# Will this change to a Trainium2 kernel pass its check?

The kernel runs 3 model parts in a row (loftr, citri, dsdec) on the 8 cores of one Trainium2 chip. It is written with Tile and Bass and kept as a source tree under src/, which a build step joins into one file. The check builds it, runs it in the instruction-level simulator with the race detector on, and compares the outputs with a reference. The source before the change passes.

## The change

~~~diff
--- a/src/citri/conv.py
+++ b/src/citri/conv.py
@@ -21,7 +21,7 @@
         at += m
     ready = (((k.pool, n.pool + 2),), ((k.pool, n.pool + 3), (k.dve, n.dve + 1)))
     return n._replace(dve=n.dve + 1, pool=n.pool + 5), ready
-def run(k, n, ready, half):
+def run(k, n, ready):
     nc, a = k.nc, k.a
     for s, b in enumerate(ORDER):
         for sem, value in ready[s // 4] if s % 4 == 0 else ():
@@ -31,8 +31,6 @@
         if s in (2, 5, 7):
             ins.then_inc(k.pe, 1)
             n = n._replace(pe=n.pe + 1)
-        if s == 4:
-            n = half(n)
     return n
 def parts(a, i):
     out, at, m = [], 0, (3, 3, 2)[i]
--- a/src/citri/gate.py
+++ b/src/citri/gate.py
@@ -26,7 +26,7 @@
     return n._replace(pe=n.pe + 1)
 def gather(k):
     exchange.broadcast(k.tc, (k.a.e2r[:], k.a.e2s[:], exchange.GATHER))
-def excite(k, n):
+def excite(k, n, more):
     nc, a = k.nc, k.a
     nc.vector.tensor_reduce(a.sq[:, 0:1], a.e2r[:, :, SQ], AX.X, OP.add).then_inc(k.dve, 1)
     nc.scalar.wait_ge(k.dve, n.dve + 1)
@@ -35,19 +35,20 @@
     for h in range(2):
         out = a.x3f[:].rearrange("p b (q h c) -> p h b q c", q=4, h=2)[:, h]
         nc.vector.tensor_tensor(out, parts[:, h, 0], parts[:, 1 - h, 1], OP.add).then_inc(k.dve, 1)
+    n, act = more(n._replace(act=n.act + 1, dve=n.dve + 3)), n.act + 1
     stream.wait(nc.tensor, k, WEX)
-    nc.tensor.wait_ge(k.act, n.act + 1)
+    nc.tensor.wait_ge(k.act, act)
     for o in range(8):
         ins = nc.tensor.matmul(a.f32(4)[:, o:o + 1], a.wex[:, o * 128:o * 128 + 128], a.sqb[:], start=True, stop=True)
     ins.then_inc(k.pe, 1)
     nc.vector.wait_ge(k.pe, n.pe + 1)
     nc.vector.tensor_tensor(a.gl[:, 1, :], a.f32(4)[:, 0:8], a.vc2[:, VEC["b_ex"]:VEC["b_ex"] + 8], OP.add).then_inc(k.dve, 1)
-    nc.scalar.wait_ge(k.dve, n.dve + 4)
+    nc.scalar.wait_ge(k.dve, n.dve + 1)
     nc.scalar.activation(out=a.gl[:, 1, :], in_=a.gl[:, 1, :], func=AF.Tanh, scale=0.5).then_inc(k.act, 1)
     nc.scalar.preload_act_table_set("natural_log_exp_and_others")
-    nc.vector.wait_ge(k.act, n.act + 2)
+    nc.vector.wait_ge(k.act, n.act + 1)
     nc.vector.scalar_tensor_tensor(a.gl[:, 2, :], a.gl[:, 1, :], 1.0, a.gl[:, 0, :], OP.add, OP.mult).then_inc(k.dve, 1)
-    return n._replace(pe=n.pe + 1, act=n.act + 2, dve=n.dve + 5)
+    return n._replace(pe=n.pe + 1, act=n.act + 1, dve=n.dve + 2)
 def forward(k, n):
     nc, a = k.nc, k.a
     x = a.e2r[:, :, X].rearrange("p r (b c) -> p b r c", b=4)
--- a/src/citri/norm.py
+++ b/src/citri/norm.py
@@ -1,26 +1,27 @@
 from src.citri import conv
 from src.citri.config import ORDER, VEC
 from src.common import consts, norms
-def run(k, n, pe, wait, filled, more):
+def run(k, n, pe, fill):
     nc, a = k.nc, k.a
     for i, (engine, copy, sem) in enumerate(((nc.scalar, nc.scalar.copy, k.act), (nc.vector, nc.vector.tensor_copy, k.dve), (nc.scalar, nc.scalar.copy, k.act))):
         engine.wait_ge(k.pe, pe - 2 + i)
         for src, b, c, m in conv.parts(a, i):
             copy(a.ub[:, b, c], src).then_inc(sem, 1)
-    n = n._replace(act=n.act + 4, dve=n.dve + 2)
-    consts.warm(k, 2, 8)
-    nc.tensor.wait_ge(k.act, n.act)
-    nc.tensor.wait_ge(k.dve, n.dve)
+    n = u = n._replace(act=n.act + 4, dve=n.dve + 2)
+    n = fill(0, n)
+    nc.tensor.wait_ge(k.act, u.act)
+    nc.tensor.wait_ge(k.dve, u.dve)
     n = norms.mean(k, n, a.ones10[:], 2, 128, [a.ub[:, b, :] for b in range(8)], a.mu2[:])
-    n = wait(n)
-    consts.warm(k, 6, 6)
+    n = fill(1, n)
     spans = (slice(0, 3), slice(3, 6), slice(6, 8))
     n = norms.center(k, n, [(src, a.c2[:, b, c], a.mu2[:, c], m) for i in range(3) for src, b, c, m in conv.parts(a, i)],
                      [(a.c2[:, s, :], a.c2q[:, s, :], 2 * i + 2) for i, s in enumerate(spans)])
-    n = filled(n)
-    n = norms.deviation(k, n, a.ones10[:], 3, 128, [(a.c2q[:, b, :], n.act - 2 + b // 3) for b in range(8)], a.eps[:, 1:2], a.rs3[:])
-    n = more(n)
-    return norms.scale(k, n, a.c2, a.rs3[:], a.h3, 128, a.vc2, [VEC["g_a"] + b for b in ORDER])
+    squares = n.act
+    n = fill(2, n)
+    n = norms.deviation(k, n, a.ones10[:], 3, 128, [(a.c2q[:, b, :], squares - 2 + b // 3) for b in range(8)], a.eps[:, 1:2], a.rs3[:])
+    act = n.act
+    n = fill(3, n)
+    return norms.scale(k, n, act, a.c2, a.rs3[:], a.h3, 128, a.vc2, [VEC["g_a"] + b for b in ORDER])
 def bias(k, n):
     k.nc.vector.wait_ge(k.act, n.act)
     bias = k.a.vc2[:, VEC["b_a"]:VEC["b_a"] + 8].rearrange("p (h q) -> p q h", h=2)
--- a/src/citri/plan.py
+++ b/src/citri/plan.py
@@ -1,8 +1,8 @@
 WUP, WDOWN, WSQ, WEX = 5, 7, 8, 16
 DENSE = (
-    "ones10 vc2 diag wup wdown wsq vr3 vc3 csb cs turn ub mu2 c2 c2q rs3 gb2 hid2 pat qs qpad whose "
+    "ones10 vc2 diag wup wdown wsq vr3 vc3 csb cs turn ub mu2 c2 c2q rs3 pat qs qpad whose "
 )
 PAIR = (
-    "ident brow pat y0o gb2 h3p hid2 vc2 wup wdown wsq ysb psend wgate wuk wukT lat3 lat4 rot wkv wex "
+    "brow pat y0o gb2 h3 h3p hid2 vc2 wup wdown wsq ysb psend wgate latT2 lat3 lat4 rot wkv wex "
 )
 
--- a/src/common/norms.py
+++ b/src/common/norms.py
@@ -25,9 +25,9 @@
     nc.scalar.wait_ge(k.act, n.act + 1)
     nc.scalar.activation(out=rstd, in_=rstd, func=AF.Exp, scale=-0.5).then_inc(k.act, 1)
     return n._replace(pe=n.pe + 1, act=n.act + 2)
-def scale(k, n, c, rstd, out, width, vectors, gains):
+def scale(k, n, act, c, rstd, out, width, vectors, gains):
     nc = k.nc
-    nc.vector.wait_ge(k.act, n.act)
+    nc.vector.wait_ge(k.act, act)
     for b, g in enumerate(gains):
         nc.vector.scalar_tensor_tensor(out[:, b, 0:width], c[:, b, :], vectors[:, g:g + 1], rstd, OP.mult, OP.mult).then_inc(k.dve, 1)
     return n._replace(dve=n.dve + len(gains))
--- a/src/dsdec/cache.py
+++ b/src/dsdec/cache.py
@@ -1,13 +1,14 @@
 from src.common import stream
 from src.dsdec.plan import LAT, ROT, WUK
 from src.common import transposes
-def keys(k, n, bank):
-    nc, a = k.nc, k.a
-    stream.wait(nc.tensor, k, WUK)
-    transposes.turn(k, bank, ((a.wuk[:, c, h, :], h * 512 + c * 128) for h in range(2) for c in range(4))).then_inc(k.pe, 1)
-    nc.vector.wait_ge(k.pe, n.pe + 1)
-    nc.vector.tensor_copy(a.wukT[:].rearrange("p h c -> p (h c)"), a.bf(bank)).then_inc(k.dve, 1)
-    return n._replace(pe=n.pe + 1, dve=n.dve + 1)
+def turn_keys(k, n, bank):
+    stream.wait(k.nc.tensor, k, WUK)
+    transposes.turn(k, bank, ((k.a.wuk[:, c, h, :], h * 512 + c * 128) for h in range(2) for c in range(4))).then_inc(k.pe, 1)
+    return n._replace(pe=n.pe + 1)
+def copy_keys(k, n, bank, pe):
+    k.nc.vector.wait_ge(k.pe, pe)
+    k.nc.vector.tensor_copy(k.a.wukT[:].rearrange("p h c -> p (h c)"), k.a.bf(bank)).then_inc(k.dve, 1)
+    return n._replace(dve=n.dve + 1)
 def turned(k, n, first, banks):
     for i, (*pair, act, dve) in enumerate(banks):
         for h in range(2):
--- a/src/dsdec/plan.py
+++ b/src/dsdec/plan.py
@@ -1,6 +1,6 @@
 LAT, WUK, WQ, ROT, WUV, WO, WGATE, WUP, WDOWN = (4, 10, 11, 13, 14, 17), 9, 12, 15, 18, 22, 23, 24, 25
 GATE = (
-    "ident ones5 eps e2r sq sqb vc2 gl wex x3f x3 x3q xg vc3 r3 r3c ones10 wq3 wkv qn qr turn wukT rot rotT lat3 lat4 lat5 latT3 latT4 latT5 wuv0 wuv1 wuv2 wdown hid2 precv yT y0o y1T "
+    "ident ones5 eps e2r sq sqb vc2 gl wex wuk x3f x3 x3q xg vc3 r3 r3c ones10 wq3 wkv qn qr turn wukT rot rotT lat3 lat4 lat5 latT3 latT4 latT5 wuv0 wuv1 wuv2 wdown hid2 precv yT y0o y1T "
 )
 ATTEND = (
     "ones5 ident eps qall qpad kvall latn lsq newg lrs vc3 krt turn latT0 latT1 latT2 latT3 latT4 latT5 rotT newT P smx sown snew dg PT whose pn PTn lat0 lat1 lat2 lat3 lat4 lat5 ctxT wuv0 wuv1 wuv2 "
--- a/src/loftr/mlp.py
+++ b/src/loftr/mlp.py
@@ -21,7 +21,7 @@
     n = filled(n)
     n = norms.deviation(k, n, a.ones5[:], 0, NP, [(a.c1q[:, b, :], n.act - 1 + b // 2) for b in range(4)], a.eps[:, 0:1], a.rs2[:])
     consts.warm(k, 1, 16)
-    return norms.scale(k, n, a.c1, a.rs2[:], a.h2, NP, a.vc1, [VEC["g_m"] + b for b in range(4)])
+    return norms.scale(k, n, n.act, a.c1, a.rs2[:], a.h2, NP, a.vc1, [VEC["g_m"] + b for b in range(4)])
 def bias(k, n):
     k.nc.vector.wait_ge(k.act, n.act)
     k.nc.vector.tensor_copy(k.a.h2[:, :, NP:NP + 1], k.a.vc1[:, VEC["b_m"]:VEC["b_m"] + 4].unsqueeze(2)).then_inc(k.dve, 1)
--- a/src/loftr/out.py
+++ b/src/loftr/out.py
@@ -1,17 +1,19 @@
 from src.citri.config import OWN_IN
 from src.common import transposes
 C = (150, 32)
-PIECES = ((OWN_IN[0], 3, 0, 0), (C, 4, 0, 0), (OWN_IN[1], 4, 512, 32))
+PIECES = ((OWN_IN[0], 4, 0, 0), (C, 5, 0, 0), (OWN_IN[1], 5, 512, 32))
 def turn(k, n):
-    for (first, m), bank, at, _ in PIECES:
+    for i, ((first, m), bank, at, _) in enumerate(PIECES):
         ins = transposes.turn(k, bank, ((k.a.y0c[:, b, first:first + m], at + b * 128) for b in range(4)))
-    ins.then_inc(k.pe, 1)
-    return n._replace(pe=n.pe + 1)
-def copy(k, n, pe, mark):
-    k.nc.vector.wait_ge(k.pe, pe)
-    for i, ((_, m), bank, at, row) in enumerate(PIECES):
-        k.nc.vector.tensor_copy(k.a.y0r[row:row + m, min(i, 1), :], k.a.bf(bank)[:m, at:at + 512]).then_inc(mark, 1)
-    return n
+        if i != 1:
+            ins.then_inc(k.pe, 1)
+    return n._replace(pe=n.pe + 2)
+def copy(k, n, pe, pieces):
+    for i in pieces:
+        (_, m), bank, at, row = PIECES[i]
+        k.nc.scalar.wait_ge(k.pe, pe - 1 + min(i, 1))
+        k.nc.scalar.copy(k.a.y0r[row:row + m, min(i, 1), :], k.a.bf(bank)[:m, at:at + 512]).then_inc(k.act, 1)
+    return n._replace(act=n.act + len(pieces))
 def stored(k, every, out):
     own = [(out[first:first + n, :], k.a.y0r[row:row + n, t, :]) for first, n, row, t in ((96, 116, 0, 0), (0, 12, 32, 1), (1024, 32, 0, 1))]
     return own + [(out[first:last, :], every[first:last, :]) for first, last in ((212, 1024), (12, 96), (1056, 1280))]
--- a/src/loftr/plan.py
+++ b/src/loftr/plan.py
@@ -4,6 +4,6 @@
     "csb "
 )
 DENSE = (
-    "ident e0 eps edge lat0 lat1 lat2 latT0 latT1 latT2 wuk wq3 sall sn sd qT neg mixT x brow wo x1b ones5 mu1 c1 c1q rs2 h2 gb1 vc1 wmup hid1 wmdown y0c y0o "
+    "ident e0 eps edge lat0 lat1 lat2 latT0 latT1 wuk wq3 sall sn sd qT neg mixT x brow wo x1b ones5 mu1 c1 c1q rs2 h2 gb1 vc1 wmup hid1 wmdown y0c y0o "
 )
 
--- a/src/schedule.py
+++ b/src/schedule.py
@@ -43,7 +43,7 @@
     return wait, lambda n: cache.copied(k, n, b, (bank,), before[0], alone=True)
 def second(k, n):
     a = k.a
-    with section(k, "dense", "01234567", plan1.DENSE + plan2.DENSE, ("h3", 1, "h3"), ("y0r", 3, "y0r")):
+    with section(k, "dense", "01234567", plan1.DENSE + plan2.DENSE, ("h3", 1, "h3"), ("y0r", 1, "y0r")):
         stream.behind(k, 1)
         n = vectors.columns(k, n)
         n = mlp.bias(k, n)
@@ -63,30 +63,41 @@
         stream.run(k, plan3.WUK, [load3.keys(k), *(load3.cache(k, b) for b in range(1, 3)), load3.queries(k)])
         down.bias(k)
         n, ready = conv.edges(k, n)
-        n = conv.run(k, n, ready, lambda n: out.copy(k, out.turn(k, n), n.pe + 1, k.mark.y0r))
+        n = conv.run(k, n, ready)
         c = n.pe
         n = vectors.blank(k, n)
-        pe, banks = [], ((6, 7, 0, 0),)
-        def more(n):
+        pe, one, two = [], ((4, 6, n.act + 5, 0),), []
+        def fill(i, n):
             pe.append(n.pe)
-            return cache.turned(k, n, 2, banks)
-        n = norm2.run(k, n, c, *between(k, 1, (4, 5, 0, 0)), more)
+            if i == 0:
+                return out.copy(k, out.turn(k, n), n.pe + 2, (0,))
+            if i == 1:
+                return cache.turned(k, n, 1, one)
+            if i == 2:
+                n = cache.copied(k, n, 1, one, pe[1], alone=True)
+                two.append((7, 4, 0, n.dve))
+                return n
+            k.nc.scalar.preload_act_table_set("gelu_apprx_tanh_and_others")
+            return out.copy(k, cache.turned(k, n, 2, two), pe[0] + 2, (1, 2))
+        n = norm2.run(k, n, c, fill)
         k.nc.vector.wait_ge(k.dve, n.dve)
         k.nc.vector.nop().then_inc(k.mark.h3, 1)
-        n, d = cache.copied(k, n, 2, banks, pe[0]), n.dve
-        n = u = up.run(k, n, True, d)
+        k.nc.scalar.wait_ge(k.act, n.act)
+        k.nc.scalar.nop().then_inc(k.mark.y0r, 1)
         close(k, n, "dense")
     k.tc.no_sync_barrier()
-    return n, [u.act - 3 + b for b in range(4)]
-def half(k, n, free):
-    with section(k, "pair", "0123", plan2.PAIR, ("gate", 3, "e2s", "45")):
+    return n, pe[3], two
+def half(k, n, pe, two):
+    with section(k, "pair", "01237", plan2.PAIR, ("gate", 3, "e2s", "45")):
         n = vectors.pad(k, n, k.a.wgate)
-        n = cache.keys(k, n, 4)
+        dve = n.dve
+        n = cache.copied(k, n, 2, two, pe)
+        n = up.run(k, n, True, dve)
         before = n.act
         stream.behind(k, 2)
         stream.run(k, plan3.LAT[3], [load3.cache(k, 3), load3.cache(k, 4), load3.rotary(k), load2.excite(k)])
         load3.latent(k)
-        n = up.run(k, n, False, free=free, between=down.rows(k, n, before))
+        n = up.run(k, n, False, free=[before - 3 + b for b in range(4)], between=down.rows(k, n, before))
         n = n._replace(pe=n.pe + 1)
         n = gate.sums(k, n, k.mark.gate)
         m, act = n, n.act
@@ -101,7 +112,8 @@
         stream.behind(k, 3)
         stream.run(k, plan3.LAT[5], load3.third(k))
         n = down.own(k, n, range(5))
-        n = gate.excite(k, n)
+        t = cache.turn_keys(k, n, 5)
+        n = gate.excite(k, t, lambda n: cache.copy_keys(k, n, 5, t.pe))
         n = w = down.own(k, n, range(5, 8))
         spots = ((2, 3, 0, 0),)
         n = cache.turned(k, n, 3, spots)
@@ -161,10 +173,10 @@
     n = first(k)
     state.gather(k)
     stream.release(k)
-    n, free = second(k, n)
+    n, *two = second(k, n)
     pair.norm(k)
     stream.release(k)
-    n = half(k, n, free)
+    n = half(k, n, *two)
     gate.gather(k)
     stream.release(k)
     pair.parts(k, n, lambda arm: rows.arm_sends(k, arm, out.places(k, k.y0), k.far.y0, k.sent.y0), k.y0[:, :], a.y0r[:])
~~~

## Review

The change moves key and cache transposes, splits the output copies and shifts tile names between sections. What does schedule.py hold in lines 1 to 80: the helper between and the body of second?

~~~text
$ cat -n src/schedule.py | sed -n '1,80p'
1	from src.citri import conv, down, gate, pair, up
2	from src.citri import load as load2
3	from src.citri import norm as norm2
4	from src.citri import out as out2
5	from src.citri import plan as plan2
6	from src.common import consts, rows, stream
7	from src.common.kernel import START
8	from src.common.sections import close, section, solo
9	from src.dsdec import cache, context, final, latent, scores, vectors, weights
10	from src.dsdec import down as down3
11	from src.dsdec import load as load3
12	from src.dsdec import mlp as mlp3
13	from src.dsdec import oproj as oproj3
14	from src.dsdec import plan as plan3
15	from src.dsdec import query as query3
16	from src.loftr import kv, load, mlp, norm, oproj, out, query, state
17	from src.loftr import plan as plan1
18	def first(k):
19	    with section(k, "state", "01234567", plan1.STATE, ("state", 4, "ssend")):
20	        load.start(k)
21	        n = consts.fixed(k, START)
22	        k.nc.tensor.wait_ge(k.dve, 1)
23	        consts.warm(k, 3, 60)
24	        n, ready = norm.run(k, n)
25	        n = p = kv.project(k, n, ready)
26	        consts.warm(k, 5, 12)
27	        n = kv.counts(k, n)
28	        n = kv.activate(k, n, p.pe)
29	        n = kv.state(k, n, k.mark.state)
30	        n = query.project(k, n)
31	        n = load2.taps(k, n)
32	        n = load2.columns(k, n)
33	        n = load.columns(k, n)
34	        n = consts.means(k, n)
35	        n = state.blank(k, n)
36	        close(k, n, "state")
37	    return n
38	def between(k, b, bank):
39	    before = []
40	    def wait(n):
41	        before.append(n.pe)
42	        return cache.turned(k, n, b, (bank,))
43	    return wait, lambda n: cache.copied(k, n, b, (bank,), before[0], alone=True)
44	def second(k, n):
45	    a = k.a
46	    with section(k, "dense", "01234567", plan1.DENSE + plan2.DENSE, ("h3", 1, "h3"), ("y0r", 3, "y0r")):
47	        stream.behind(k, 1)
48	        n = vectors.columns(k, n)
49	        n = mlp.bias(k, n)
50	        n = norm2.bias(k, n)
51	        n = conv.diagonals(k, n, range(8))
52	        n = down.begin(k, n)
53	        stream.run(k, plan1.WMUP, [*load.weights(k, "w_mup", "w_mdown"), load3.cache(k, 0)])
54	        consts.warm(k, 5, 30)
55	        n = state.total(k, n)
56	        n = query.mix(k, n)
57	        n = o = oproj.run(k, n)
58	        n = mlp.norm(k, n, *between(k, 0, (3, 4, 0, 0)))
59	        n = mlp.up(k, n)
60	        n = vectors.turn(k, n)
61	        n = mlp.down(k, n)
62	        stream.run(k, plan2.WUP, load2.second(k, o.pe))
63	        stream.run(k, plan3.WUK, [load3.keys(k), *(load3.cache(k, b) for b in range(1, 3)), load3.queries(k)])
64	        down.bias(k)
65	        n, ready = conv.edges(k, n)
66	        n = conv.run(k, n, ready, lambda n: out.copy(k, out.turn(k, n), n.pe + 1, k.mark.y0r))
67	        c = n.pe
68	        n = vectors.blank(k, n)
69	        pe, banks = [], ((6, 7, 0, 0),)
70	        def more(n):
71	            pe.append(n.pe)
72	            return cache.turned(k, n, 2, banks)
73	        n = norm2.run(k, n, c, *between(k, 1, (4, 5, 0, 0)), more)
74	        k.nc.vector.wait_ge(k.dve, n.dve)
75	        k.nc.vector.nop().then_inc(k.mark.h3, 1)
76	        n, d = cache.copied(k, n, 2, banks, pe[0]), n.dve
77	        n = u = up.run(k, n, True, d)
78	        close(k, n, "dense")
79	    k.tc.no_sync_barrier()
80	    return n, [u.act - 3 + b for b in range(4)]
~~~

What does schedule.py hold in lines 81 to 160: the body of half and the sections after it?

~~~text
$ cat -n src/schedule.py | sed -n '81,160p'
81	def half(k, n, free):
82	    with section(k, "pair", "0123", plan2.PAIR, ("gate", 3, "e2s", "45")):
83	        n = vectors.pad(k, n, k.a.wgate)
84	        n = cache.keys(k, n, 4)
85	        before = n.act
86	        stream.behind(k, 2)
87	        stream.run(k, plan3.LAT[3], [load3.cache(k, 3), load3.cache(k, 4), load3.rotary(k), load2.excite(k)])
88	        load3.latent(k)
89	        n = up.run(k, n, False, free=free, between=down.rows(k, n, before))
90	        n = n._replace(pe=n.pe + 1)
91	        n = gate.sums(k, n, k.mark.gate)
92	        m, act = n, n.act
93	        n = down.partial(k, n, range(1), act)
94	        n = gate.squeeze(k, n, k.mark.gate)
95	        n = down.partial(k, n, range(1, 8), act)
96	        close(k, n, "pair")
97	    return n
98	def third(k, n):
99	    a = k.a
100	    with section(k, "gate", "01234567", plan3.GATE, ("kvs", 1, "kvs"), ("qs", 2, "qs"), ("y1r", 1, "y1r")):
101	        stream.behind(k, 3)
102	        stream.run(k, plan3.LAT[5], load3.third(k))
103	        n = down.own(k, n, range(5))
104	        n = gate.excite(k, n)
105	        n = w = down.own(k, n, range(5, 8))
106	        spots = ((2, 3, 0, 0),)
107	        n = cache.turned(k, n, 3, spots)
108	        consts.warm(k, 5, 6)
109	        n = gate.forward(k, n)
110	        n = f = query3.norm(k, n)
111	        n = c = cache.copied(k, n, 3, spots, w.pe, alone=True)
112	        n = h = down.scaled(k, n, w.pe)
113	        n = query3.project(k, n, f, (k.dve, c.dve), k.mark.kvs)
114	        n = query3.absorb(k, n, k.mark.qs)
115	        k.nc.tensor.wait_ge(k.mark.qs, 2)
116	        n = g = down.gated(k, n, h.act)
117	        n = cache.rotary(k, n, (1, 2, 3))
118	        consts.warm(k, 6, 10)
119	        n = cache.latents(k, n, 4, ((4, 0, 0), (5, 7, 0)))
120	        n = out2.turn(k, n, g.dve, k.mark.y1r)
121	        close(k, n, "gate")
122	    return n
123	def fourth(k, n):
124	    with section(k, "attend", "01234567", plan3.ATTEND, ("mixs", 1, "mixs")):
125	        stream.behind(k, 4)
126	        stream.run(k, plan3.WUV + 3, load3.fourth(k))
127	        t = latent.turn(k, n)
128	        n = p = scores.pack(k, t)
129	        n = final.blank(k, n)
130	        n = vectors.pad(k, n, k.a.wupg)
131	        n = g = latent.gains(k, n, t.pe)
132	        k.nc.tensor.wait_ge(k.act, p.act)
133	        k.nc.tensor.wait_ge(k.dve, p.dve)
134	        n = scores.past(k, n, 0, range(2))
135	        n = key = latent.sums(k, n)
136	        n = u = scores.past(k, n, 0, range(2, 5))
137	        n = weights.maximum(k, n, 0, u.pe)
138	        n = scores.new(k, n, key.dve)
139	        n = b = weights.bias(k, n, 0)
140	        n = e = weights.powers(k, n, 0, b.dve)
141	        n = v = scores.past(k, n, 1, range(5))
142	        n = f = weights.factors(k, n, 0, e.act)
143	        n = c = weights.turn(k, n, 0, f.dve)
144	        n = weights.maximum(k, n, 1, v.pe)
145	        n = b = weights.bias(k, n, 1)
146	        n = x = latent.back(k, n, key.dve)
147	        consts.warm(k, 7, 8)
148	        n = e = weights.powers(k, n, 1, b.dve)
149	        n = context.context(k, n, 0, (0, 1), ((k.act, c.act), (k.dve, x.dve)))
150	        n = f = weights.factors(k, n, 1, e.act)
151	        n = c = weights.turn(k, n, 1, f.dve)
152	        n = context.context(k, n, 0, (2, 3), ())
153	        n = context.context(k, n, 1, range(4), ((k.dve, c.dve),))
154	        n = context.copies(k, n, n.pe)
155	        n = context.mix(k, n, k.mark.mixs)
156	        consts.warm(k, 3, 24)
157	        close(k, n, "attend")
158	    return n
159	def run(k):
160	    a = k.a
~~~

conv.run loses its half argument in the change. What does citri/conv.py hold on the banks of the convolution, its waits, and the parts function that names the sources of ub and c2?

~~~text
$ cat -n src/citri/conv.py | sed -n '1,43p'
1	from src.citri.config import CONV_N, FIRST, ORDER, OWN_IN, OWN_OUT, TAPS
2	from src.common.ops import OP, spread
3	from src.common.gemm import product
4	BANKS = (0, 1, 7)
5	def diagonals(k, n, blocks):
6	    for b in blocks:
7	        taps = k.a.vc2[:, 0:88].rearrange("p (j b) -> p j b", b=8)[:, :, b]
8	        k.nc.gpsimd.affine_select(out=k.a.diag[:, b], in_=spread(taps, 2, 128), compare_op=OP.is_equal, fill=0.0, base=0,
9	                                  pattern=[[0, TAPS], [-1, 128]], channel_multiplier=1).then_inc(k.pool, 1)
10	    return n._replace(pool=n.pool + len(blocks))
11	def edges(k, n):
12	    nc, a = k.nc, k.a
13	    early, late = (128, 5, 2), (122, 6, 3)
14	    for engine, sem, h, (first, m, e) in ((nc.gpsimd, k.pool, 0, early), (nc.gpsimd, k.pool, 0, late), (nc.vector, k.dve, 1, early), (nc.gpsimd, k.pool, 1, late)):
15	        cols = a.y0c[:, 2 * h:2 * h + 2, first:first + m]
16	        engine.wait_ge(*((k.act, n.act) if h else (k.dve, n.dve)))
17	        engine.tensor_scalar(cols, cols, a.edge[:, e:e + 1], None, OP.mult).then_inc(sem, 1)
18	    at = 0
19	    for first, m in OWN_IN:
20	        nc.gpsimd.tensor_copy(a.y0o[:, :, at:at + m], a.y0c[:, :, first:first + m]).then_inc(k.pool, 1)
21	        at += m
22	    ready = (((k.pool, n.pool + 2),), ((k.pool, n.pool + 3), (k.dve, n.dve + 1)))
23	    return n._replace(dve=n.dve + 1, pool=n.pool + 5), ready
24	def run(k, n, ready, half):
25	    nc, a = k.nc, k.a
26	    for s, b in enumerate(ORDER):
27	        for sem, value in ready[s // 4] if s % 4 == 0 else ():
28	            nc.tensor.wait_ge(sem, value)
29	        out = a.f32(BANKS[s // 3])[:, (s % 3) * CONV_N:(s % 3 + 1) * CONV_N]
30	        ins = product(k, out, ((a.diag[:, b, j, :], a.y0c[:, b % 4, FIRST + j:FIRST + j + CONV_N]) for j in range(TAPS)))
31	        if s in (2, 5, 7):
32	            ins.then_inc(k.pe, 1)
33	            n = n._replace(pe=n.pe + 1)
34	        if s == 4:
35	            n = half(n)
36	    return n
37	def parts(a, i):
38	    out, at, m = [], 0, (3, 3, 2)[i]
39	    bank = a.f32(BANKS[i])[:, 0:m * CONV_N].rearrange("p (b c) -> p b c", b=m)
40	    for first, n in OWN_OUT:
41	        out.append((bank[:, :, first:first + n], slice(3 * i, 3 * i + m), slice(at, at + n), m))
42	        at += n
43	    return out
~~~

The new fill steps use the cache functions turned and copied; keys is split into turn_keys and copy_keys, which third uses. What does dsdec/cache.py hold on their waits and increments?

~~~text
$ cat -n src/dsdec/cache.py | sed -n '1,41p'
1	from src.common import stream
2	from src.dsdec.plan import LAT, ROT, WUK
3	from src.common import transposes
4	def keys(k, n, bank):
5	    nc, a = k.nc, k.a
6	    stream.wait(nc.tensor, k, WUK)
7	    transposes.turn(k, bank, ((a.wuk[:, c, h, :], h * 512 + c * 128) for h in range(2) for c in range(4))).then_inc(k.pe, 1)
8	    nc.vector.wait_ge(k.pe, n.pe + 1)
9	    nc.vector.tensor_copy(a.wukT[:].rearrange("p h c -> p (h c)"), a.bf(bank)).then_inc(k.dve, 1)
10	    return n._replace(pe=n.pe + 1, dve=n.dve + 1)
11	def turned(k, n, first, banks):
12	    for i, (*pair, act, dve) in enumerate(banks):
13	        for h in range(2):
14	            k.nc.tensor.wait_ge(*((k.dve, dve) if h else (k.act, act)))
15	            if h == 0:
16	                stream.wait(k.nc.tensor, k, LAT[first + i])
17	            cols = [slice(128 * (2 * h + c), 128 * (2 * h + c) + 128) for c in range(2)]
18	            transposes.turn(k, pair[h], ((k.a.lat[first + i][:, j, cols[c]], c * 512 + j * 128) for c in range(2) for j in range(4))).then_inc(k.pe, 1)
19	    return n._replace(pe=n.pe + 2 * len(banks))
20	def copied(k, n, first, banks, pe, alone=False):
21	    nc = k.nc
22	    act, dve = (nc.scalar, nc.scalar.copy, k.act), (nc.vector, nc.vector.tensor_copy, k.dve)
23	    for i, (*pair, _, _) in enumerate(banks):
24	        for h, (engine, copy, sem) in enumerate((dve if alone else act, dve)):
25	            engine.wait_ge(k.pe, pe + 2 * i + h + 1)
26	            copy(k.a.latT[first + i][:, 2 * h:2 * h + 2, :].rearrange("p c s -> p (c s)"), k.a.bf(pair[h])).then_inc(sem, 1)
27	    m = len(banks)
28	    return n._replace(act=n.act + (0 if alone else m), dve=n.dve + (2 * m if alone else m))
29	def latents(k, n, first, banks):
30	    banks = [(x, y, n.act + left, n.dve + left) for x, y, left in banks]
31	    return copied(k, turned(k, n, first, banks), first, banks, n.pe)
32	def rotary(k, n, banks):
33	    nc, a = k.nc, k.a
34	    stream.wait(nc.tensor, k, ROT)
35	    for i in range(3):
36	        bank = a.bf(banks[i])
37	        transposes.turn(k, banks[i], ((a.rot[:, 2 * i + b, j, :], b * 512 + j * 128) for b in range(2) for j in range(4))).then_inc(k.pe, 1)
38	        engine, copy, sem = ((nc.scalar, nc.scalar.copy, k.act) if i == 1 else (nc.vector, nc.vector.tensor_copy, k.dve))
39	        engine.wait_ge(k.pe, n.pe + i + 1)
40	        copy(a.rotT[:, 2 * i:2 * i + 2, :].rearrange("p b s -> p (b s)"), bank[0:64, :]).then_inc(sem, 1)
41	    return n._replace(pe=n.pe + 3, act=n.act + 1, dve=n.dve + 2)
~~~

norm2.run calls norms.mean, center, deviation and scale. What does common/norms.py hold on banks, waits and counts?

~~~text
$ cat -n src/common/norms.py | sed -n '1,33p'
1	from src.common.ops import AF, OP, spread
2	from src.common.gemm import product
3	def mean(k, n, ones, bank, width, rounded, mu):
4	    nc = k.nc
5	    out = k.a.f32(bank)[:, 0:width]
6	    product(k, out, ((ones, r) for r in rounded)).then_inc(k.pe, 1)
7	    nc.scalar.wait_ge(k.pe, n.pe + 1)
8	    nc.scalar.copy(mu, out).then_inc(k.act, 1)
9	    return n._replace(pe=n.pe + 1, act=n.act + 1)
10	def center(k, n, parts, squares):
11	    nc = k.nc
12	    nc.vector.wait_ge(k.act, n.act)
13	    for src, out, mu, m in parts:
14	        nc.vector.tensor_tensor(out, src, spread(mu, 1, m), OP.subtract).then_inc(k.dve, 1)
15	    for src, out, after in squares:
16	        nc.scalar.wait_ge(k.dve, n.dve + after)
17	        nc.scalar.activation(out=out, in_=src, func=AF.Square).then_inc(k.act, 1)
18	    return n._replace(act=n.act + len(squares), dve=n.dve + len(parts))
19	def deviation(k, n, ones, bank, width, squares, eps, rstd):
20	    nc = k.nc
21	    out = k.a.f32(bank)[:, 0:width]
22	    product(k, out, ((ones, s, (k.act, after)) for s, after in squares)).then_inc(k.pe, 1)
23	    nc.scalar.wait_ge(k.pe, n.pe + 1)
24	    nc.scalar.activation(out=rstd, in_=out, func=AF.Ln, bias=eps).then_inc(k.act, 1)
25	    nc.scalar.wait_ge(k.act, n.act + 1)
26	    nc.scalar.activation(out=rstd, in_=rstd, func=AF.Exp, scale=-0.5).then_inc(k.act, 1)
27	    return n._replace(pe=n.pe + 1, act=n.act + 2)
28	def scale(k, n, c, rstd, out, width, vectors, gains):
29	    nc = k.nc
30	    nc.vector.wait_ge(k.act, n.act)
31	    for b, g in enumerate(gains):
32	        nc.vector.scalar_tensor_tensor(out[:, b, 0:width], c[:, b, :], vectors[:, g:g + 1], rstd, OP.mult, OP.mult).then_inc(k.dve, 1)
33	    return n._replace(dve=n.dve + len(gains))
~~~

The first up.run moves from dense to pair in the change. What does citri/up.py hold on its waits, banks, tiles and increments?

~~~text
$ cat -n src/citri/up.py | sed -n '1,29p'
1	from src.citri.config import ORDER, SUM, VEC
2	from src.citri.pair import HALF
3	from src.citri.plan import WUP
4	from src.common import stream
5	from src.common.gemm import block, product
6	from src.common.ops import AF, OP
7	def run(k, n, own, dve=0, free=(), between=None):
8	    nc, a = k.nc, k.a
9	    x, j, width = (a.h3, 0, 129) if own else (a.h3p, 1, 128)
10	    if not own:
11	        nc.tensor.wait_ge(k.pair.h3, HALF)
12	    for o in range(8):
13	        out = a.f32(o % 4)
14	        if o >= 4 or not own:
15	            nc.tensor.wait_ge(k.act, n.act + o - 3 if o >= 4 else free[o])
16	        ready = [[(k.dve, dve - 7 + i), stream.landed(k, WUP + b // 4)] if own and o == 0 else [] for i, b in enumerate(ORDER)]
17	        product(k, out[:, 0:width], ((block(a.wup, b, o), x[:, i, 0:width], *ready[i]) for i, b in enumerate(ORDER))).then_inc(k.pe, 1)
18	        if own:
19	            at = VEC["b_up"] + o
20	            nc.vector.wait_ge(k.pe, n.pe + o + 1)
21	            nc.vector.tensor_tensor(a.gb2[:, o:o + 1], out[:, 128:129], a.vc2[:, at:at + 1], OP.add).then_inc(k.dve, 1)
22	            nc.scalar.wait_ge(k.dve, n.dve + o + 1)
23	        nc.scalar.wait_ge(k.pe, n.pe + o + 1)
24	        with nc.allow_low_precision(reason="sums of 128 positions as operands of PE"):
25	            nc.scalar.activation(out=a.hid2[:, o, j, 0:128], in_=out[:, 0:128], func=AF.Gelu_apprx_tanh, bias=a.gb2[:, o:o + 1],
26	                                 accum_out=a.hid2[:, o, j, SUM:SUM + 1]).then_inc(k.act, 1)
27	        if between:
28	            between(o)
29	    return n._replace(pe=n.pe + 8, act=n.act + 8, dve=n.dve + (8 if own else 0))
~~~

up.py lines 9 to 11 show that the own half reads h3 and the other half waits on k.pair.h3 at HALF. Points of the change to check: h3 used in pair, bank 7 shared, and y0r mark 1 instead of 3. What does citri/pair.py do with h3, h3p and psend?

~~~text
$ grep -rnE . src/citri/pair.py
1:from src.common import exchange
2:from src.common.sections import solo
3:HALF = 16
4:def norm(k):
5:    with solo(k, "pair", k.a.h3[:], k.a.h3p[:]):
6:        exchange.to_partner(k, ((k.mark.h3, 1),), k.a.h3p[:], k.a.h3[:], k.pair.h3, k.pair.credit)
7:        k.nc.gpsimd.nop().then_inc(k.mark.pair, 1)
8:    k.tc.no_sync_barrier()
9:def parts(k, n, more, *tensors):
10:    with solo(k, "parts", k.a.psend[:], k.a.precv[:], *tensors):
11:        exchange.to_partner(k, ((k.pair.credit, HALF), (k.act, n.act)), k.a.precv[:], k.a.psend[:], k.pair.parts, more=more)
12:        k.nc.gpsimd.nop().then_inc(k.mark.parts, 1)
13:    k.tc.no_sync_barrier()
~~~

up.py and cache.py wait through stream.landed and stream.wait. What do the lines of stream.py do with the ring semaphores, the go semaphore and behind?

~~~text
$ grep -rnE . src/common/stream.py
1:from src.common.kernel import RING
2:def run(k, first, loads):
3:    sp = k.nc.sync
4:    for i, (out, src, credits) in enumerate(loads, first):
5:        if i >= RING:
6:            sp.wait_ge(k.ring[i % RING], 16 * (i // RING))
7:        for sem, value in credits:
8:            sp.wait_ge(sem, value)
9:        sp.dma_start(out=out, in_=src).then_inc(k.ring[i % RING], 16)
10:def landed(k, i):
11:    return k.ring[i % RING], 16 * (i // RING + 1)
12:def wait(engine, k, i):
13:    engine.wait_ge(*landed(k, i))
14:def release(k):
15:    k.tc.no_sync_barrier()
16:    k.nc.gpsimd.nop().then_inc(k.go, 1)
17:    k.tc.no_sync_barrier()
18:def behind(k, i):
19:    k.nc.sync.wait_ge(k.go, i)
~~~

The between argument of up.run is what down.rows returns, and schedule.py also calls down.begin, bias, own, partial and scaled. What does citri/down.py hold on them?

~~~text
$ cat -n src/citri/down.py | sed -n '1,70p'
1	from src.citri.config import NEXT, SUM, VEC
2	from src.citri.pair import HALF
3	from src.citri.plan import WDOWN
4	from src.common import stream
5	from src.common.gemm import block, product
6	from src.common.ops import AF, OP
7	W, BANK = 14, 5
8	def begin(k, n):
9	    a = k.a
10	    k.nc.gpsimd.memset(a.pat[:, 0:6], 1.0).then_inc(k.pool, 1)
11	    k.nc.gpsimd.memset(a.pat[:, 6:7], 128.0).then_inc(k.pool, 1)
12	    k.nc.gpsimd.memset(a.pat[:, 7:14], 0.0).then_inc(k.pool, 1)
13	    return n._replace(pool=n.pool + 3)
14	def bias(k):
15	    k.nc.sync.dma_start(out=k.a.brow[0:1, 0:2, :].rearrange("o i c -> o (i c)"), in_=k.ins["citri_b_down0"].rearrange("(o c) -> o c", o=1)).then_inc(k.small.bdown, 16)
16	def rows(k, n, act):
17	    nc, a = k.nc, k.a
18	    out = [a.f32(BANK)[:, o * W:o * W + W] for o in range(8)]
19	    def piece(i):
20	        nc.tensor.wait_ge(k.act, act + i + 1)
21	        for o in range(8):
22	            ins = nc.tensor.matmul(out[o], block(a.wdown, i, o), a.hid2[:, i, :, NEXT.start:SUM + 1:2], start=False, stop=i == 7, skip_group_check=True)
23	        return ins
24	    def between(o):
25	        if o == 0:
26	            stream.wait(nc.tensor, k, WDOWN)
27	            nc.tensor.wait_ge(k.small.bdown, 16)
28	            nc.tensor.wait_ge(k.act, act)
29	            for i in range(8):
30	                nc.tensor.matmul(out[i], a.brow[:, i // 4, i % 4 * 128:i % 4 * 128 + 128], a.pat[:], start=i == 0, stop=False, skip_group_check=True)
31	        elif o > 1:
32	            piece(o - 2)
33	        if o == 7:
34	            piece(6)
35	            piece(7).then_inc(k.pe, 1)
36	    return between
37	def partial(k, n, blocks, act):
38	    nc, a = k.nc, k.a
39	    for i, o in enumerate(blocks):
40	        out = a.f32(o % 4)[:, 0:128]
41	        if o >= 4:
42	            nc.tensor.wait_ge(k.act, act + o - 3)
43	        product(k, out, ((block(a.wdown, i, o), a.hid2[:, i, 1, 0:128]) for i in range(8))).then_inc(k.pe, 1)
44	        at = VEC["b_down"] + o
45	        nc.scalar.wait_ge(k.pe, n.pe + i + 1)
46	        nc.scalar.activation(out=a.psend[:, o, :], in_=out, func=AF.Identity, bias=a.vc2[:, at:at + 1]).then_inc(k.act, 1)
47	    return n._replace(pe=n.pe + len(blocks), act=n.act + len(blocks))
48	def own(k, n, blocks):
49	    for o in blocks:
50	        ins = product(k, k.a.f32(6 + o // 4)[:, o % 4 * 128:o % 4 * 128 + 128], ((block(k.a.wdown, i, o), k.a.hid2[:, i, 0, 0:128]) for i in range(8)))
51	        if o % 4 == 3:
52	            ins.then_inc(k.pe, 1)
53	            n = n._replace(pe=n.pe + 1)
54	    return n
55	def scaled(k, n, pe):
56	    for o in range(8):
57	        k.nc.scalar.wait_ge(k.pe, pe - 1 + o // 4)
58	        k.nc.scalar.mul(k.a.yT[:, o, :], k.a.f32(6 + o // 4)[:, o % 4 * 128:o % 4 * 128 + 128], k.a.gl[:, 2, o:o + 1]).then_inc(k.act, 1)
59	    return n._replace(act=n.act + 8)
60	def gated(k, n, act):
61	    nc, a = k.nc, k.a
62	    nc.vector.wait_ge(k.pair.parts, HALF)
63	    for o in range(8):
64	        nc.vector.scalar_tensor_tensor(a.y1T[:, o, :], a.precv[:, o, :], a.gl[:, 2, o:o + 1], a.y0o[:, o % 4, :], OP.mult, OP.add).then_inc(k.dve, 1)
65	    nc.vector.wait_ge(k.act, act)
66	    for h in range(2):
67	        s = slice(4 * h, 4 * h + 4)
68	        nc.vector.wait_ge(k.dve, n.dve + 4 * h + 4)
69	        nc.vector.tensor_tensor(a.y1T[:, s, :], a.y1T[:, s, :], a.yT[:, s, :], OP.add).then_inc(k.dve, 1)
70	    return n._replace(dve=n.dve + 10)
~~~

gate.excite receives a more callback in the change. What does citri/gate.py hold on banks 4 and 5, the sums and squeeze, and the counters?

~~~text
$ cat -n src/citri/gate.py | sed -n '1,61p'
1	from src.citri.config import NEXT, VEC
2	from src.citri.down import BANK, W
3	from src.citri.plan import WEX, WSQ
4	from src.common import exchange, stream
5	from src.common.ops import AF, AX, OP, spread
6	from src.common.gemm import product
7	ROWS, X, SQ = slice(0, 96), slice(96, 120), 120
8	def sums(k, n, mark):
9	    nc, a = k.nc, k.a
10	    y = a.f32(BANK)[:, 0:8 * W].rearrange("p (b j c) -> p b j c", b=8, j=2)
11	    nc.gpsimd.wait_ge(k.pool, n.pool)
12	    nc.gpsimd.tensor_copy(a.e2s[:, X].rearrange("p (b c) -> p b c", b=4), a.y0o[:, :, NEXT]).then_inc(mark, 1)
13	    nc.vector.wait_ge(k.pe, n.pe)
14	    with nc.allow_low_precision(reason="sums of all positions as operands of PE"):
15	        nc.vector.tensor_reduce(a.ysb[:], y[:, :, :, 6], AX.X, OP.add).then_inc(k.dve, 1)
16	    nc.vector.tensor_copy(a.e2s[:, ROWS].rearrange("p (b j c) -> p b j c", b=8, j=2), y[:, :, :, 0:6]).then_inc(mark, 1)
17	    return n._replace(dve=n.dve + 1)
18	def squeeze(k, n, mark):
19	    nc, a = k.nc, k.a
20	    stream.wait(nc.tensor, k, WSQ)
21	    nc.tensor.wait_ge(k.dve, n.dve)
22	    out = a.f32(4)[:, 0:1]
23	    product(k, out, ((a.wsq[:, i, :], a.ysb[:, i:i + 1]) for i in range(8))).then_inc(k.pe, 1)
24	    nc.vector.wait_ge(k.pe, n.pe + 1)
25	    nc.vector.tensor_copy(a.e2s[:, SQ:SQ + 1], out).then_inc(mark, 1)
26	    return n._replace(pe=n.pe + 1)
27	def gather(k):
28	    exchange.broadcast(k.tc, (k.a.e2r[:], k.a.e2s[:], exchange.GATHER))
29	def excite(k, n):
30	    nc, a = k.nc, k.a
31	    nc.vector.tensor_reduce(a.sq[:, 0:1], a.e2r[:, :, SQ], AX.X, OP.add).then_inc(k.dve, 1)
32	    nc.scalar.wait_ge(k.dve, n.dve + 1)
33	    nc.scalar.activation(out=a.sqb[:], in_=a.sq[:, 0:1], func=AF.Relu, scale=1 / 1024, bias=a.vc2[:, VEC["b_sq"]:VEC["b_sq"] + 1]).then_inc(k.act, 1)
34	    parts = a.e2r[:, :, ROWS].rearrange("p (q h) (b j c) -> p h j b q c", h=2, b=8, j=2)
35	    for h in range(2):
36	        out = a.x3f[:].rearrange("p b (q h c) -> p h b q c", q=4, h=2)[:, h]
37	        nc.vector.tensor_tensor(out, parts[:, h, 0], parts[:, 1 - h, 1], OP.add).then_inc(k.dve, 1)
38	    stream.wait(nc.tensor, k, WEX)
39	    nc.tensor.wait_ge(k.act, n.act + 1)
40	    for o in range(8):
41	        ins = nc.tensor.matmul(a.f32(4)[:, o:o + 1], a.wex[:, o * 128:o * 128 + 128], a.sqb[:], start=True, stop=True)
42	    ins.then_inc(k.pe, 1)
43	    nc.vector.wait_ge(k.pe, n.pe + 1)
44	    nc.vector.tensor_tensor(a.gl[:, 1, :], a.f32(4)[:, 0:8], a.vc2[:, VEC["b_ex"]:VEC["b_ex"] + 8], OP.add).then_inc(k.dve, 1)
45	    nc.scalar.wait_ge(k.dve, n.dve + 4)
46	    nc.scalar.activation(out=a.gl[:, 1, :], in_=a.gl[:, 1, :], func=AF.Tanh, scale=0.5).then_inc(k.act, 1)
47	    nc.scalar.preload_act_table_set("natural_log_exp_and_others")
48	    nc.vector.wait_ge(k.act, n.act + 2)
49	    nc.vector.scalar_tensor_tensor(a.gl[:, 2, :], a.gl[:, 1, :], 1.0, a.gl[:, 0, :], OP.add, OP.mult).then_inc(k.dve, 1)
50	    return n._replace(pe=n.pe + 1, act=n.act + 2, dve=n.dve + 5)
51	def forward(k, n):
52	    nc, a = k.nc, k.a
53	    x = a.e2r[:, :, X].rearrange("p r (b c) -> p b r c", b=4)
54	    t = a.x3f[:].rearrange("p b (r c) -> p b r c", r=8)
55	    out = a.x3[:].rearrange("p b (r c) -> p b r c", r=8)
56	    nc.vector.wait_ge(k.dve, n.dve)
57	    nc.vector.tensor_tensor(a.x3f[:], a.x3f[:], spread(a.gl[:, 2, :], 2, 48), OP.mult).then_inc(k.dve, 1)
58	    nc.vector.wait_ge(k.dve, n.dve + 1)
59	    for h in range(2):
60	        nc.vector.tensor_tensor(out[:, 4 * h:4 * h + 4], t[:, 4 * h:4 * h + 4], x, OP.add).then_inc(k.dve, 1)
61	    return n._replace(dve=n.dve + 3)
~~~

conv.py lines 14 to 28 make PE wait, through edges, for the act and dve counts reached after mlp.down. Which banks do mlp.norm, mlp.up and mlp.down in loftr/mlp.py write, and do those counts cover the readers of banks 4, 5 and 6?

~~~text
$ cat -n src/loftr/mlp.py | sed -n '1,61p'
1	from src.common import consts, norms, stream
2	from src.common.ops import AF, OP
3	from src.loftr.config import NP, VEC
4	from src.loftr.plan import WMDOWN, WMUP
5	from src.common.gemm import block, product
6	def norm(k, n, wait, filled):
7	    nc, a = k.nc, k.a
8	    half = [a.f32(5 + h)[:, 0:2 * NP].rearrange("p (b c) -> p b c", b=2) for h in range(2)]
9	    nc.vector.wait_ge(k.pe, n.pe - 1)
10	    nc.vector.tensor_copy(a.x1b[:, 0:2, :], half[0]).then_inc(k.dve, 1)
11	    nc.scalar.wait_ge(k.pe, n.pe)
12	    nc.scalar.copy(a.x1b[:, 2:4, :], half[1]).then_inc(k.act, 1)
13	    n = n._replace(act=n.act + 1, dve=n.dve + 1)
14	    consts.warm(k, 1, 6)
15	    nc.tensor.wait_ge(k.act, n.act)
16	    nc.tensor.wait_ge(k.dve, n.dve)
17	    n = norms.mean(k, n, a.ones5[:], 7, NP, [a.x1b[:, b, :] for b in range(4)], a.mu1[:])
18	    n = wait(n)
19	    n = norms.center(k, n, [(half[h], a.c1[:, 2 * h:2 * h + 2, :], a.mu1[:], 2) for h in range(2)],
20	                     [(a.c1[:, 2 * h:2 * h + 2, :], a.c1q[:, 2 * h:2 * h + 2, :], h + 1) for h in range(2)])
21	    n = filled(n)
22	    n = norms.deviation(k, n, a.ones5[:], 0, NP, [(a.c1q[:, b, :], n.act - 1 + b // 2) for b in range(4)], a.eps[:, 0:1], a.rs2[:])
23	    consts.warm(k, 1, 16)
24	    return norms.scale(k, n, a.c1, a.rs2[:], a.h2, NP, a.vc1, [VEC["g_m"] + b for b in range(4)])
25	def bias(k, n):
26	    k.nc.vector.wait_ge(k.act, n.act)
27	    k.nc.vector.tensor_copy(k.a.h2[:, :, NP:NP + 1], k.a.vc1[:, VEC["b_m"]:VEC["b_m"] + 4].unsqueeze(2)).then_inc(k.dve, 1)
28	    return n._replace(dve=n.dve + 1)
29	def up(k, n):
30	    nc, a = k.nc, k.a
31	    stream.wait(nc.tensor, k, WMUP)
32	    for o in range(8):
33	        out = a.f32(1 + o % 4)
34	        if o >= 4:
35	            nc.tensor.wait_ge(k.act, n.act + o - 3)
36	        product(k, out[:, 0:NP + 1], ((block(a.wmup, i, o), a.h2[:, i, :], *[(k.dve, n.dve - 3 + i)] * (o == 0)) for i in range(4))).then_inc(k.pe, 1)
37	        at = VEC["b_mup"] + o
38	        nc.vector.wait_ge(k.pe, n.pe + o + 1)
39	        nc.vector.tensor_tensor(a.gb1[:, o:o + 1], out[:, NP:NP + 1], a.vc1[:, at:at + 1], OP.add).then_inc(k.dve, 1)
40	        nc.scalar.wait_ge(k.dve, n.dve + o + 1)
41	        nc.scalar.activation(out=a.hid1[:, o, :], in_=out[:, 0:NP], func=AF.Gelu_apprx_tanh, bias=a.gb1[:, o:o + 1]).then_inc(k.act, 1)
42	    return n._replace(pe=n.pe + 8, act=n.act + 8, dve=n.dve + 8)
43	def down(k, n):
44	    nc, a = k.nc, k.a
45	    stream.wait(nc.tensor, k, WMDOWN)
46	    nc.scalar.preload_act_table_set("natural_log_exp_and_others")
47	    for o in range(4):
48	        at = (o % 2) * NP
49	        out = a.f32(5 + o // 2)[:, at:at + NP]
50	        ins = product(k, out, ((block(a.wmdown, i, o), a.hid1[:, i, :], *[(k.act, n.act - 7 + i)] * (o == 0)) for i in range(8)), start=False, shared=True)
51	        if o % 2:
52	            ins.then_inc(k.pe, 1)
53	    for o in range(4):
54	        src = a.f32(5 + o // 2)[:, (o % 2) * NP:(o % 2) * NP + NP]
55	        bias = a.vc1[:, VEC["b_mdown"] + o:VEC["b_mdown"] + o + 1]
56	        (nc.vector, nc.scalar)[o // 2].wait_ge(k.pe, n.pe + o // 2 + 1)
57	        if o < 2:
58	            nc.vector.tensor_scalar(a.y0c[:, o, :], src, bias, None, OP.add).then_inc(k.dve, 1)
59	        else:
60	            nc.scalar.activation(out=a.y0c[:, o, :], in_=src, func=AF.Identity, bias=bias).then_inc(k.act, 1)
61	    return n._replace(pe=n.pe + 2, act=n.act + 2, dve=n.dve + 2)
~~~

New hazard in third: schedule.py line 108 calls consts.warm(k, 5, 6) after turn_keys fills bank 5. What does consts.warm write, and with which waits?

~~~text
$ cat -n src/common/consts.py | sed -n '1,46p'
1	import math
2	import concourse.bass as bass
3	import numpy as np
4	from src.common import transposes
5	from src.common.ops import AF, OP
6	from src.loftr.config import EPS, EPS_MIX, ROWS, SMALL
7	def fixed(k, n):
8	    nc, a = k.nc, k.a
9	    for t, v in ((a.ones5[:], 1 / 512), (a.brow[:], 0.0), (a.e0[:], 0.0)):
10	        nc.vector.memset(t, v).then_inc(k.dve, 1)
11	    nc.vector.wait_ge(k.dve, n.dve + 3)
12	    for t, v in ((a.e0[0:1, :], 1.0), *((a.eps[:, i:i + 1], v) for i, v in enumerate((EPS, EPS_MIX, EPS_MIX * SMALL, math.log(SMALL))))):
13	        nc.vector.memset(t, v).then_inc(k.dve, 1)
14	    nc.gpsimd.memset(a.ident[:], 0.0).then_inc(k.pool, 1)
15	    nc.gpsimd.wait_ge(k.pool, n.pool + 1)
16	    nc.gpsimd.affine_select(out=a.ident[:], in_=a.ident[:], compare_op=OP.not_equal, fill=1.0, base=0, pattern=[[-1, 128]], channel_multiplier=1).then_inc(k.pool, 1)
17	    return n._replace(dve=n.dve + 8, pool=n.pool + 2)
18	def means(k, n):
19	    for t, v in ((k.a.ones10[:], 1 / 1024), (k.a.ones11[:], 1 / 2048)):
20	        k.nc.vector.memset(t, v).then_inc(k.dve, 1)
21	    return n._replace(dve=n.dve + 2)
22	def warm(k, bank, count):
23	    for i in range(count):
24	        k.nc.tensor.matmul(k.a.f32(bank)[:, 0:128], k.a.ones5[:], k.a.ones5[:], start=True, stop=True)
25	def edges(k, engine, pid):
26	    table = np.ones((8, 128, 4), np.float32)
27	    own = np.zeros(256, np.float32)
28	    for first, count, before, after in ROWS:
29	        own[first + before:first + count - after] = 1
30	    table[:, :, 0], table[:, :, 1] = own[:128], own[128:]
31	    table[0, :, 2] = 0
32	    table[7, :, 3] = 0
33	    masks = k.nc.inline_tensor(table, name="masks")
34	    engine.dma_start(out=k.a.edge[:], in_=masks[bass.ds(pid, 1), :, :].rearrange("o p f -> (o p) f")).then_inc(k.small.edge, 16)
35	def rows(engine, sem, tile, vectors):
36	    at = 0
37	    for v in vectors:
38	        flat = v.rearrange("(r c) -> r c", c=128) if len(v.shape) == 1 else v.rearrange("j (b c) -> (j b) c", c=128)
39	        engine.dma_start(out=tile[at:at + flat.shape[0], :], in_=flat).then_inc(sem, 16)
40	        at += flat.shape[0]
41	def turn(k, n, rows, count, bank, out):
42	    nc, a = k.nc, k.a
43	    transposes.turn(k, bank, ((rows[0:count, :], 0),)).then_inc(k.pe, 1)
44	    nc.scalar.wait_ge(k.pe, n.pe + 1)
45	    nc.scalar.activation(out=out, in_=a.bf(bank)[:, 0:count], func=AF.Copy).then_inc(k.act, 1)
46	    return n._replace(pe=n.pe + 1, act=n.act + 1)
~~~

consts.py lines 22 to 24 show that warm writes columns 0 to 127 of the named bank with PE. schedule.py line 108 names bank 5, the bank that turn_keys now fills and DVE copies. Does the check report the unordered PE write over that copy?

## Verdict

1. The change moves the key transposes from pair, bank 4, to third, bank 5, and copies them on DVE inside gate.excite. It also moves the own up.run to pair and reorders the fills in dense.
2. Dense banks: conv.py lines 14 to 22 with mlp.py lines 53 to 61 place the earlier readers before PE passes edges. Bank 4 then waits for act base+5 (four ub copies, one y0r copy), and for the lat1 copies before lat2. Bank 7 is covered by the squares that deviation waits for. This point is closed.
3. The counts in up.run, free and excite agree with the increments in up.py and gate.py. h3 is sent after mark.h3 (pair.py lines 5 to 7), and the h3 reads wait on dve. y0r has one increment for its mark of 1. This point is closed.
4. Bank 5 in third: before, the keys were read from bank 4 in pair, and squeeze waited on dve. Now PE runs turn_keys, the excite product, own, turned with (2,3,0,0), then consts.warm(k, 5, 6) at schedule.py line 108.
5. PE waits there for ring loads, zero counts and the Relu's act count; that Relu waits for the first DVE increment in excite, which precedes copy_keys. Nothing makes PE wait for copy_keys, and warm writes f32 columns 0 to 127 of bank 5. This weighs most: an unordered write against a read, a data race.

Forecast: data race.

## The check

~~~text
tile_stack_loftr_citri_dsdec.py: 49 modules, 1671 lines
E   concourse.bass_interp.WorkerRaceCondition: Worker process crashed during simulation: 1 (exit code 1), 2 (exit code 1), 4 (exit code 1), 6 (exit code 1), 7 (exit code 1), 8 (exit code 1)
E   Worker 1 raised bass_rust.PsumBankConflict: PSUM bank conflict (core 0): PE WRITE(bank5) and the earlier DVE READ(bank5) both use PSUM bank 5, partitions 0-31, and nothing orders them: the earlier instruction is DVE instruction #102 and engine PE is only synchronized with DVE instructions through #99. Two engines may not access one 2048-byte PSUM bank within the same 32-partition quadrant at the same time, reads included and whether or not their bytes overlap (here partitions 0-127 on DVE and 0-127 on PE): the bank is one single-ported RAM per partition and the hardware does not arbitrate. On trn2 the NEFF runs to completion and NRT reports TRAINIUM_NC_ERROR_TYPE_PSUM_COLLISION (NRT_EXEC_COMPLETED_WITH_ERR, code 1004), a colliding read can return corrupted data and a colliding Activation or DVE write is mostly dropped; measured for every pairing of a PE write, an Activation read or write and a DVE read or write in one block, clean across quadrants and across banks. Order the two with a semaphore wait, or put them on different banks. (neuron-cc's scheduler fences such pairs, in a 
E   Prior Instruction I-3201 : DVE TensorCopy wait:S[mark_gate]>=3 out=[dt.bfloat16@timed_kernel/wukT_245_set:[[1024, 128], [1, 1024]]] in=[dt.bfloat16@bank5_set:[[1024, 128], [1, 1024]]]  update:S[at_dve]++1 layer=timed_kernel
E   Current Instruction I-3262 :  PE Matmult out=[dt.float32@bank5_set:[[512, 128], [1, 128]]] in=[dt.bfloat16@timed_kernel/ones5_95_set:[[128, 128], [1, 128]], dt.bfloat16@timed_kernel/ones5_95_set:[[128, 128], [1, 128]]] start_tensor_calc=True stop_tensor_calc=True tile_size=(128, 128) tile_position=(0, 0)  layer=timed_kernel
E   Prior READ AP: PhysicalAccessPattern(ap=[[1024, 128], [1, 1024]], offset=0, dtype=dt.bfloat16, dynamic_ap_info=None, memref='bank5', memsetref='bank5_set', shape_register=None, bass_ap=None)
E   Current WRITE AP: PhysicalAccessPattern(ap=[[512, 128], [1, 128]], offset=0, dtype=dt.float32, dynamic_ap_info=None, memref='bank5', memsetref='bank5_set', shape_register=None, bass_ap=None)
E   Prior Instruction Traceback:
E     File "test_sim_stack_loftr_citri_dsdec.py", line 1161, in test_tile_stack_loftr_citri_dsdec
E       _rtest()
E     File "test_sim_stack_loftr_citri_dsdec.py", line 867, in test_tile_stack_loftr_citri_dsdec
E       _ret = tile_stack_loftr_citri_dsdec_kernel(tc, ins, outs)
E     File "src/main.py:9, in tile_stack_loftr_citri_dsdec_kernel
E       schedule__run(common_kernel__Kernel(tc, ins, outs))
E     File "src/schedule.py:183, in schedule__run
E       n = schedule__third(k, n)
E     File "src/schedule.py:116, in schedule__third
E       n = citri_gate__excite(k, t, lambda n: dsdec_cache__copy_keys(k, n, 5, t.pe))
E     File "src/citri/gate.py:38, in citri_gate__excite
E       n, act = more(n._replace(act=n.act + 1, dve=n.dve + 3)), n.act + 1
E     File "src/schedule.py:116, in <lambda>
E       n = citri_gate__excite(k, t, lambda n: dsdec_cache__copy_keys(k, n, 5, t.pe))
E     File "src/dsdec/cache.py:10, in dsdec_cache__copy_keys
E       k.nc.vector.tensor_copy(k.a.wukT[:].rearrange("p h c -> p (h c)"), k.a.bf(bank)).then_inc(k.dve, 1)
E   Current Instruction Traceback:
E     File "test_sim_stack_loftr_citri_dsdec.py", line 1161, in test_tile_stack_loftr_citri_dsdec
E       _rtest()
E     File "test_sim_stack_loftr_citri_dsdec.py", line 867, in test_tile_stack_loftr_citri_dsdec
E       _ret = tile_stack_loftr_citri_dsdec_kernel(tc, ins, outs)
E     File "src/main.py:9, in tile_stack_loftr_citri_dsdec_kernel
E       schedule__run(common_kernel__Kernel(tc, ins, outs))
E     File "src/schedule.py:183, in schedule__run
E       n = schedule__third(k, n)
E     File "src/schedule.py:120, in schedule__third
E       common_consts__warm(k, 5, 6)
E     File "src/common/consts.py:24, in common_consts__warm
E       k.nc.tensor.matmul(k.a.f32(bank)[:, 0:128], k.a.ones5[:], k.a.ones5[:], start=True, stop=True)
E   (The other workers' errors are in this exception's `raised`, and on stderr.)
1 failed
~~~

## Finding the cause

The message shows the DVE copy of bank 5 to wukT unordered with the warm of schedule.py line 120 on the changed source. The message offers a semaphore wait or different banks; the second way takes a bank with no unordered reader at that point. Which banks does dsdec/query.py write after it, and with which waits, in norm, project and absorb?

~~~text
$ cat -n src/dsdec/query.py | sed -n '1,64p'
1	from src.common import exchange, stream
2	from src.common.ops import AF, OP, spread
3	from src.dsdec.config import VEC
4	from src.dsdec.plan import WQ
5	from src.common.gemm import product
6	def norm(k, n):
7	    nc, a = k.nc, k.a
8	    nc.scalar.wait_ge(k.dve, n.dve)
9	    nc.scalar.activation(out=a.x3q[:], in_=a.x3[:], func=AF.Square).then_inc(k.act, 1)
10	    nc.vector.wait_ge(k.dve, n.dve)
11	    for i in range(2):
12	        g = a.vc3[:, VEC["g_a"] + 8 * i:VEC["g_a"] + 8 * i + 8]
13	        nc.vector.tensor_tensor(a.xg[:, 8 * i:8 * i + 8, :], a.x3[:], spread(g, 2, 48), OP.mult).then_inc(k.dve, 1)
14	    nc.tensor.wait_ge(k.act, n.act + 1)
15	    product(k, a.f32(5)[:, 0:48], ((a.ones10[:], a.x3q[:, b, :]) for b in range(8))).then_inc(k.pe, 1)
16	    product(k, a.f32(0)[0:48, 0:1], ((a.x3q[:, b, :], a.ones10[:, 0:1]) for b in range(8))).then_inc(k.pe, 1)
17	    for i, (out, src, m) in enumerate(((a.r3[:], a.f32(5)[:, 0:48], 128), (a.r3c[:], a.f32(0)[0:48, 0:1], 48))):
18	        nc.scalar.wait_ge(k.pe, n.pe + i + 1)
19	        nc.scalar.activation(out=out, in_=src, func=AF.Ln, bias=a.eps[:m, 1:2]).then_inc(k.act, 1)
20	        nc.scalar.wait_ge(k.act, n.act + 2 * i + 2)
21	        nc.scalar.activation(out=out, in_=out, func=AF.Exp, scale=-0.5).then_inc(k.act, 1)
22	    return n._replace(pe=n.pe + 2, act=n.act + 5, dve=n.dve + 2)
23	def project(k, n, factor, left, mark):
24	    nc, a = k.nc, k.a
25	    q, r, kv = a.f32(1)[:, 0:96], a.f32(2)[0:64, 0:96], a.f32(3)[0:48, 0:72]
26	    stream.wait(nc.tensor, k, WQ)
27	    for out, at, m in ((q, 0, 128), (r, 128, 64)):
28	        if m == 64:
29	            nc.tensor.wait_ge(*left)
30	        for h in range(2):
31	            c = slice(h * 192 + at, h * 192 + at + m)
32	            ready = [[(k.dve, factor.dve - 1 + i // 8)] if i % 8 == 0 else [] for i in range(16)]
33	            ins = product(k, out[:, h * 48:h * 48 + 48], ((a.wq3[:, i, c], a.xg[:, i, :], *ready[i]) for i in range(16)))
34	        ins.then_inc(k.pe, 1)
35	    nc.tensor.wait_ge(k.small.latent, 16)
36	    product(k, kv, ((a.xg[:, i, :], a.wkv[:, i, :]) for i in range(16))).then_inc(k.pe, 1)
37	    nc.vector.wait_ge(k.act, factor.act - 2)
38	    for i, (out, src, m) in enumerate(((a.qn, q, 128), (a.qr, r, 64))):
39	        nc.vector.wait_ge(k.pe, n.pe + i + 1)
40	        nc.vector.tensor_tensor(out[:], src.rearrange("p (h t) -> p h t", h=2), spread(a.r3[0:m, :], 1, 2), OP.mult).then_inc(k.dve, 1)
41	    nc.scalar.wait_ge(k.act, factor.act)
42	    nc.scalar.wait_ge(k.pe, n.pe + 3)
43	    nc.scalar.activation(out=a.kvs[:], in_=kv, func=AF.Copy, scale=a.r3c[:, 0:1]).then_inc(mark, 1)
44	    return n._replace(pe=n.pe + 3, dve=n.dve + 2)
45	def absorb(k, n, mark):
46	    nc, a = k.nc, k.a
47	    nc.tensor.wait_ge(k.act, n.act)
48	    nc.tensor.wait_ge(k.dve, n.dve - 1)
49	    for c in range(4):
50	        for h in range(2):
51	            at = (2 * c + h) * 48
52	            ins = nc.tensor.matmul(a.f32(5)[:, at:at + 48], a.wukT[:, h, c * 128:c * 128 + 128], a.qn[:, h, :], start=True, stop=True)
53	    ins.then_inc(k.pe, 1)
54	    nc.tensor.wait_ge(k.dve, n.dve)
55	    nc.tensor.matmul(a.f32(0)[0:64, 0:96], a.turn[:], a.qr[:].rearrange("p h t -> p (h t)"), start=True, stop=True).then_inc(k.pe, 1)
56	    nc.scalar.wait_ge(k.pe, n.pe + 1)
57	    qs = a.qs[:].rearrange("p s i b -> p i s b")
58	    nc.scalar.copy(qs[:, 0:8], a.f32(5)[:, 0:384].rearrange("p (i s b) -> p i s b", i=8, s=8)).then_inc(mark, 1)
59	    nc.vector.wait_ge(k.pe, n.pe + 2)
60	    nc.vector.tensor_copy(qs[0:64, 8:10], a.f32(0)[0:64, 0:96].rearrange("p (i s b) -> p i s b", i=2, s=8)).then_inc(mark, 1)
61	    return n._replace(pe=n.pe + 2)
62	def scatter(k):
63	    exchange.broadcast(k.tc, (k.a.kvall[:], k.a.kvs[:], dict(rearrange="R (S b) c -> S b R c")),
64	                       (k.a.qall[:].rearrange("p r i b -> p r (i b)"), k.a.qs[:].rearrange("p s i b -> p (s i b)"), dict(rearrange="R p (S f) -> S p R f")))
~~~

The message names warm on bank 5 as the current writer. Which lines of src/ call consts.warm, with which banks, and how do they stand in the changed schedule.py?

~~~text
$ grep -rnE 'consts\.warm|spots|turn_keys|copy_keys' src
src/schedule.py:23:        consts.warm(k, 3, 60)
src/schedule.py:26:        consts.warm(k, 5, 12)
src/schedule.py:54:        consts.warm(k, 5, 30)
src/schedule.py:115:        t = cache.turn_keys(k, n, 5)
src/schedule.py:116:        n = gate.excite(k, t, lambda n: cache.copy_keys(k, n, 5, t.pe))
src/schedule.py:118:        spots = ((2, 3, 0, 0),)
src/schedule.py:119:        n = cache.turned(k, n, 3, spots)
src/schedule.py:120:        consts.warm(k, 5, 6)
src/schedule.py:123:        n = c = cache.copied(k, n, 3, spots, w.pe, alone=True)
src/schedule.py:130:        consts.warm(k, 6, 10)
src/schedule.py:159:        consts.warm(k, 7, 8)
src/schedule.py:168:        consts.warm(k, 3, 24)
src/schedule.py:194:        consts.warm(k, 3, 32)
src/schedule.py:206:        consts.warm(k, 6, 24)
src/schedule.py:216:        consts.warm(k, 1, 30)
src/common/arena.py:63:    spots, marks = {}, {}
src/common/arena.py:67:        spots.update(got)
src/common/arena.py:74:    put("psend", spots["c2"][0], PSEND, 2048)
src/common/arena.py:88:    return spots, marks
src/common/arena.py:91:        spots, marks = plan()
src/common/arena.py:94:        for name, (offset, shape, dtype) in spots.items():
src/loftr/norm.py:46:    consts.warm(k, 3, 24)
src/loftr/norm.py:50:    consts.warm(k, 3, 8)
src/loftr/mlp.py:14:    consts.warm(k, 1, 6)
src/loftr/mlp.py:23:    consts.warm(k, 1, 16)
src/dsdec/cache.py:4:def turn_keys(k, n, bank):
src/dsdec/cache.py:8:def copy_keys(k, n, bank, pe):
~~~

The warm of schedule.py line 120 is the PE writer of bank 5 without a wait, and query.py lines 14 and 15 write bank 5 next after a wait that follows forward. Bank 1 is claimed by gate and written again at query.py lines 25 to 33. Does the check pass with the warm moved there?

The message names a PSUM bank conflict on core 0: a PE matmul of consts.warm, called at src/schedule.py line 120, writes bank 5 while the DVE copy to wukT may still read it. The change put the key transposes into bank 5 at line 115, and copy_keys, passed to gate.excite at line 116, reads that bank on DVE. After turn_keys PE waits for ring loads, for zero counts and for the Relu's act count; the Relu's wait on k.dve is for the reduction before copy_keys. PE is therefore synchronized with DVE through instruction 99, and the copy is instruction 102. Before the change the keys lay in bank 4 in pair, so the warm on bank 5 did not meet that copy.

~~~diff
--- a/src/schedule.py
+++ b/src/schedule.py
@@ -117,7 +117,7 @@
         n = w = down.own(k, n, range(5, 8))
         spots = ((2, 3, 0, 0),)
         n = cache.turned(k, n, 3, spots)
-        consts.warm(k, 5, 6)
+        consts.warm(k, 1, 6)
         n = gate.forward(k, n)
         n = f = query3.norm(k, n)
         n = c = cache.copied(k, n, 3, spots, w.pe, alone=True)
~~~

The kernel likely passes. The warm then writes bank 1, whose readers in pair are likely closed by the section's entry. The next writer of bank 5 is query3.norm, whose PE wait on the Square follows gate.forward on DVE and so the key copy.

~~~text
tile_stack_loftr_citri_dsdec.py: 49 modules, 1671 lines
Relative error of output 0 in the simulator: 2.717e-03
Relative error of output 1 in the simulator: 4.004e-03
Relative error of output 2 in the simulator: 4.576e-03
1 passed
~~~

## Why

In the changed src/schedule.py, function third, turn_keys fills PSUM bank 5 on PE and copy_keys reads it on DVE into wukT inside gate.excite. The later consts.warm(k, 5, 6) writes bank 5 on PE with no wait of its own. PE had waited on k.act for the Relu, whose wait on k.dve is for the reduction ahead of the copy. Worker 1 raised PsumBankConflict: PE was synchronized with DVE through instruction 99, while the copy was 102. Changing only the warm's bank from 5 to 1 made the check pass, which bears this out.

In these runs the warm failed on the bank that a DVE key copy, unordered with it, was reading; it held with the keys copied from bank 4 in pair, and with the warm on bank 1 after the patch.

Read before the verdict: src/schedule.py:1-80, src/schedule.py:81-160, src/citri/conv.py:1-43, src/dsdec/cache.py:1-41, src/common/norms.py:1-33, src/citri/up.py:1-29, src/citri/down.py:1-70, src/citri/gate.py:1-61, src/loftr/mlp.py:1-61, src/common/consts.py:1-46.
